# Will this change to a Trainium2 kernel pass its check?

The kernel runs 3 model parts in a row (tinyllama, hgrn, minicpm2) on the 8 cores of one Trainium2 chip. It is written with Tile and Bass and kept as a source tree under src/, which a build step joins into one file. The check builds it, runs it in the instruction-level simulator with the race detector on, and compares the outputs with a reference. The source before the change passes.

## The change

~~~diff
--- a/src/hgrn/plan.py
+++ b/src/hgrn/plan.py
@@ -2,7 +2,7 @@
 from src.hgrn.config import KT
 BUFFERS = [
     ("wg2", KT * 576 * 2, "upA", "gatesB"), ("wp2", KT * 256 * 2, "upA", "proj2B"),
-    ("wgu2", KT * 1024 * 2, "gatesA", "proj3"), ("wd2", 4 * 1536 * 2, "gatesB", "proj3"),
+    ("wgu2", KT * 1024 * 2, "gatesA", "proj3"), ("wd2", 4 * 1536 * 2, "gatesA", "proj3"),
     ("half_bias", 8, "in", "gatesB"), ("bias_o", 512, "in", "proj2B"), ("ones_row", 384, "in", "proj2B"),
     ("row3", 768, "gatesA", "gatesB", 2), ("gate_pre", 768, "gatesA", "gatesB", 2), ("gate_tanh", 768, "gatesA", "gatesB", 2),
     ("keep", 768, "gatesA", "gatesB", 4), ("leave", 768, "gatesA", "gatesB", 2), ("feed", 768, "gatesA", "gatesB", 4),
--- a/src/minicpm2/plan.py
+++ b/src/minicpm2/plan.py
@@ -4,8 +4,8 @@
 BUFFERS = [
     ("k_past", SEQS * BLOCKS * 64 * 2, "upA", "gatesB"), ("v_past", SEQS * BLOCKS * 64 * 2, "tail", "mix"),
     ("kT3", PAIRS * 642 * 2, "mid", "scores"),
-    ("wq3", KT * 320 * 2, "up2", "qkv3"), ("wp3", KT * 256 * 2, "up2", "proj3"),
-    ("wgu3", KT * 960 * 2, "tail", "up3"), ("wd3", 4 * 1536 * 2, "tail", "up3"),
+    ("wq3", KT * 320 * 2, "tail", "qkv3"), ("wp3", KT * 256 * 2, "qkv3", "proj3"),
+    ("wgu3", KT * 960 * 2, "qkv3", "up3"), ("wd3", 4 * 1536 * 2, "qkv3", "up3"),
     ("h3", KT * 24 * 2, "qkv3", "qkv3"), ("flat3", 1280, "qkv3", "qkv3"), ("angles3", 128, "in", "qkv3"),
     ("rot3", 1024, "qkv3", "qkv3", 3), ("turned3", 512, "qkv3", "qkv3"), ("new_v", 128, "in", "mix"),
     ("qz", 1880, "in", "scores"), ("own3", 48, "in", "mix"), ("spread3", 48, "mix", "mix"),
--- a/src/minicpm2/qkv.py
+++ b/src/minicpm2/qkv.py
@@ -26,15 +26,14 @@
     h, scale = gained(cx, cx["x3_all"], "minicpm2_g_a", "h3")
     ps = cx.bank([SEQS, 320], F32, (0,))
     for k in range(KT):
-        nc.tensor.matmul(ps[:], lhsT=h[:, k // 2, k % 2, :], rhs=w[:, k, :], start=k == 0, stop=k == KT - 1)
-    yield
+        last = nc.tensor.matmul(ps[:], lhsT=h[:, k // 2, k % 2, :], rhs=w[:, k, :], start=k == 0, stop=k == KT - 1)
+    yield last
     flat = cx.tile("flat3", [SEQS, 5, 2, 32], F32)
     nc.vector.tensor_scalar(out=flat[:], in0=ps[:].rearrange("t (h s e) -> t h s e", s=2, e=32), scalar1=scale[:], scalar2=None, op0=ALU.mult)
     nc.vector.tensor_copy(cx["new_v"][:SEQS], flat[:, 4].rearrange("t s e -> t (s e)"))
     turned = _rotate(cx, flat)
     yield
     _place(cx, turned)
-    yield
 def _rotate(cx, flat):
     nc, a = cx.nc, cx["angles3"]
     cos, sin = (a[:, i, :].unsqueeze(1).to_broadcast([SEQS, 4, 32]) for i in range(2))
--- a/src/schedule.py
+++ b/src/schedule.py
@@ -68,7 +68,7 @@
     some(up, 1)
     go(summed)
     go(up)
-    cx.stream.feed("wgu2")
+    cx.stream.feed("wgu2", "wd2")
     go(gates.run(cx, A, (0, 1, 2, 3, 4)), scan.run(cx, A))
     down, projected = mlp1.down(cx, B, ANY), project2.run(cx, A, 6)
     some(down, 6)
@@ -84,9 +84,7 @@
     cx.stream.hold(some(up, 1))
     go(summed, scale)
     some(up, 1)
-    go(finish1.store(cx, A, 6))
     go(gates.run(cx, B, (0, 1, 2, 3, 4)))
-    cx.stream.feed("wd2", "wq3", "wp3")
     go(scan.run(cx, B))
     go(up, mlp2.down(cx, A, ANY))
     projected = project2.run(cx, B, 6)
@@ -96,16 +94,27 @@
     go(projected, turning)
     tail, scale = mlp2.up(cx, TAIL, B, ANY, early=True), mlp2.row(cx, B)
     cx.stream.hold(some(tail, 1))
-    cx.stream.feed("v_past", "wgu3", "wd3")
-    go(scale, tail, mlp2.down(cx, TAIL, ANY))
+    cx.stream.feed("wq3", "v_past")
+    go(scale, finish1.store(cx, A, 6), tail)
+    tail = mlp2.down(cx, TAIL, ANY)
+    some(tail, 2)
+    go(finish1.store(cx, B, 5), tail)
 def minicpm2(cx):
     body = (unit for stage in (mlp2.up(cx, BODY, B, (0, 1, 2)), mlp2.down(cx, BODY, (0, 1, 2))) for unit in stage)
-    go(finish2.reduce(cx, A, A, 6), finish1.store(cx, B, 5))
+    go(finish2.reduce(cx, A, A, 6))
+    some(body, 1)
     go(finish2.reduce(cx, TAIL, B, 6))
     some(body, 1)
-    for step in (qkv3.run(cx), scores.run(cx), mix.run(cx)):
-        for _ in step:
-            some(body, 1)
+    asking = qkv3.run(cx)
+    cx.stream.hold(some(asking, 1))
+    cx.stream.feed("wp3", "wgu3", "wd3")
+    some(body, 1)
+    go(asking)
+    for step, units in ((scores.run(cx), (1, 0)), (mix.run(cx), (0, 0))):
+        for count in units:
+            some(step, 1)
+            some(body, count)
+        go(step)
     go(body, finish2.store(cx, A, 2))
     go(project3.run(cx))
     go(finish2.reduce(cx, BODY, B, 2), finish2.store(cx, B, 0))
~~~

## Review

Nothing has been printed yet beyond the change itself, which moves buffer lifetimes in two plan.py files, weight feeds and stage orders in src/schedule.py. Which files make up src/, so that the placement of buffers and the stream of weights can be located?

~~~text
$ wc -l src/*
    1 src/NAME
  206 src/build.py
   33 src/common/arena.py
    6 src/common/chunks.py
   45 src/common/consts.py
   27 src/common/ctx.py
   53 src/common/exchange.py
   19 src/common/glu.py
    7 src/common/matmul.py
   52 src/common/norm.py
   42 src/common/residual.py
   14 src/common/softmax.py
   39 src/common/stream.py
   16 src/common/timeline.py
    6 src/common/transpose.py
   37 src/common/vectors.py
    9 src/common/weave.py
   13 src/hgrn/config.py
   23 src/hgrn/finish.py
   41 src/hgrn/gates.py
   32 src/hgrn/mlp.py
   39 src/hgrn/plan.py
   17 src/hgrn/project.py
   17 src/hgrn/scan.py
    8 src/main.py
   13 src/minicpm2/cache.py
   16 src/minicpm2/config.py
   22 src/minicpm2/finish.py
   39 src/minicpm2/mix.py
   29 src/minicpm2/mlp.py
   40 src/minicpm2/plan.py
   23 src/minicpm2/project.py
   58 src/minicpm2/qkv.py
   13 src/minicpm2/scores.py
  112 src/schedule.py
   58 src/tinyllama/attention.py
   14 src/tinyllama/config.py
   15 src/tinyllama/finish.py
   44 src/tinyllama/inputs.py
   53 src/tinyllama/mlp.py
   40 src/tinyllama/plan.py
   26 src/tinyllama/project.py
   53 src/tinyllama/qkv.py
 1470 total
~~~

The listing showed 43 files, 42 of them .py files, among them src/schedule.py with 112 lines, src/common/arena.py, src/common/stream.py and src/common/timeline.py. What does src/schedule.py do before the change, and which order of stages do the moved calls replace?

~~~text
$ cat -n src/schedule.py | sed -n '33,112p'
33	    inputs.load_small(cx)
34	    vectors.load(cx)
35	    consts.build(cx)
36	    qkv3.prepare(cx)
37	    cx.stream.feed("wo1")
38	    cx.stream.feed("wgu1", count=9)
39	    vectors.turn_first(cx)
40	def tinyllama(cx):
41	    qkv1.run(cx)
42	    vectors.turn(cx)
43	    gates.prepare(cx)
44	    attention.run(cx, {1: lambda: attention.send(cx, A), 2: lambda: attention.send(cx, B)})
45	    first, second = project1.run(cx, A, 0), project1.run(cx, B, 1)
46	    some(first, 1)
47	    some(second, 1)
48	    go(first)
49	    up, scale = mlp1.up_by_rows(cx, A), mlp1.row(cx, A)
50	    cx.stream.hold(some(up, 1))
51	    cx.stream.feed("wgu1", "wd1", "wg2", "wp2", "k_past")
52	    p1.pad_down(cx)
53	    go(second)
54	    some(up, 6)
55	    some(scale, 1)
56	    some(up, 3)
57	    go(scale)
58	    some(up, 4)
59	    scale, down = mlp1.row(cx, B), mlp1.down(cx, A, ANY)
60	    some(scale, 1)
61	    go(up)
62	    some(down, 1)
63	    go(scale, down)
64	def hgrn(cx):
65	    up, summed = mlp1.up(cx, B), finish1.reduce(cx, A, 6)
66	    some(up, 3)
67	    some(summed, 1)
68	    some(up, 1)
69	    go(summed)
70	    go(up)
71	    cx.stream.feed("wgu2")
72	    go(gates.run(cx, A, (0, 1, 2, 3, 4)), scan.run(cx, A))
73	    down, projected = mlp1.down(cx, B, ANY), project2.run(cx, A, 6)
74	    some(down, 6)
75	    some(projected, 1)
76	    some(down, 1)
77	    go(projected, down)
78	    turning = cache.turn(cx, lambda: cx.spare)
79	    cx.spare = (2, 3)
80	    some(turning, 6)
81	    summed, up, scale = finish1.reduce(cx, B, 6), mlp2.up(cx, A, A, (0, 1, 4, 5), early=True), mlp2.row(cx, A)
82	    some(summed, 1)
83	    some(scale, 1)
84	    cx.stream.hold(some(up, 1))
85	    go(summed, scale)
86	    some(up, 1)
87	    go(finish1.store(cx, A, 6))
88	    go(gates.run(cx, B, (0, 1, 2, 3, 4)))
89	    cx.stream.feed("wd2", "wq3", "wp3")
90	    go(scan.run(cx, B))
91	    go(up, mlp2.down(cx, A, ANY))
92	    projected = project2.run(cx, B, 6)
93	    some(projected, 1)
94	    cx.spare = (2, 3)
95	    some(turning, 3)
96	    go(projected, turning)
97	    tail, scale = mlp2.up(cx, TAIL, B, ANY, early=True), mlp2.row(cx, B)
98	    cx.stream.hold(some(tail, 1))
99	    cx.stream.feed("v_past", "wgu3", "wd3")
100	    go(scale, tail, mlp2.down(cx, TAIL, ANY))
101	def minicpm2(cx):
102	    body = (unit for stage in (mlp2.up(cx, BODY, B, (0, 1, 2)), mlp2.down(cx, BODY, (0, 1, 2))) for unit in stage)
103	    go(finish2.reduce(cx, A, A, 6), finish1.store(cx, B, 5))
104	    go(finish2.reduce(cx, TAIL, B, 6))
105	    some(body, 1)
106	    for step in (qkv3.run(cx), scores.run(cx), mix.run(cx)):
107	        for _ in step:
108	            some(body, 1)
109	    go(body, finish2.store(cx, A, 2))
110	    go(project3.run(cx))
111	    go(finish2.reduce(cx, BODY, B, 2), finish2.store(cx, B, 0))
112	    go(mlp3.up(cx), mlp3.down(cx), finish3.run(cx))
~~~

The listing showed src/common/stream.py with 39 lines, the likely place of feed and hold. How does feed place a weight in memory, and what does hold record to order the transfers?

~~~text
$ cat -n src/common/stream.py | sed -n '1,39p'
1	from concourse import mybir
2	from src.common.ctx import BF16
3	WINDOW = 2 << 20
4	class Stream:
5	    def __init__(self, cx, loads):
6	        self.cx, self.started, self.gate = cx, [], None
7	        self.loads = {name: (shape, pieces) for name, shape, pieces in loads}
8	        self.open = {}
9	    def feed(self, *names, count=None, queue=None):
10	        for name in names:
11	            if name not in self.open:
12	                shape, pieces = self.loads[name]
13	                self.open[name] = pieces(self.cx.ins, self.cx.tile(name, shape, BF16))
14	            todo = self.open[name]
15	            for _ in range(len(todo) if count is None else count):
16	                self._start(*todo.pop(0), queue)
17	    def hold(self, instruction):
18	        self.gate = instruction
19	    def _start(self, dst, src, queue=None):
20	        load, size = (queue or self.cx.nc.sync).dma_start(out=dst, in_=src), 2
21	        for n in dst.shape:
22	            size *= n
23	        flying = size
24	        for other, bytes in reversed(self.started):
25	            flying += bytes
26	            if flying > WINDOW:
27	                self._after(load, other, "window of the weight stream")
28	                break
29	        if self.gate is not None:
30	            self._after(load, self.gate, "held for an exchange")
31	            self.gate = None
32	        self.started.append((load, size))
33	    def _after(self, load, other, reason):
34	        how = mybir.DependencyInfo(mybir.DependencyClass.Sync, mybir.DependencyReason.DATA)
35	        self.cx.tc.add_manual_dep(load.ins, other.ins.name, how, reason=reason)
36	def ktiles(dst, src, chunk):
37	    src = src.rearrange("(kt p) n -> p kt n", p=128)
38	    n = src.shape[1]
39	    return [(dst[:, k : min(k + chunk, n)], src[:, k : min(k + chunk, n)]) for k in range(0, n, chunk)]
~~~

The listing showed src/common/arena.py with 33 lines, the likely place where buffers receive offsets. How are offsets chosen from the lifetimes in the plans, and is an overlap refused?

~~~text
$ cat -n src/common/arena.py | sed -n '1,33p'
1	import random
2	from src.common.timeline import STAGE
3	LIMIT = 207 * 1024
4	ALIGN = 64
5	TRIES = 400
6	def solve(buffers):
7	    rows = []
8	    for name, size, first, last, *slots in buffers:
9	        step, slots = -(-size // ALIGN) * ALIGN, slots[0] if slots else 1
10	        rows.append((step * slots, name, STAGE[first], STAGE[last], step, slots))
11	    assert len({r[1] for r in rows}) == len(rows), "two buffers share a name"
12	    tops = []
13	    for seed in range(TRIES):
14	        shuffle = random.Random(seed)
15	        weight = {r[1]: r[0] * (r[3] - r[2] + 2) * shuffle.uniform(0.4, 1.0) for r in rows}
16	        places, top = _place(sorted(rows, key=lambda r: (-weight[r[1]], r[1])))
17	        if top <= LIMIT:
18	            return places
19	        tops.append(top)
20	    raise AssertionError(f"no room: {min(tops)}; needed by stage {_needed(rows)}")
21	def _place(rows):
22	    placed, places = [], {}
23	    for total, name, first, last, step, slots in rows:
24	        at = 0
25	        for low, high in sorted((o, o + t) for o, t, f, l in placed if f <= last and first <= l):
26	            if at + total <= low:
27	                break
28	            at = max(at, high)
29	        placed.append((at, total, first, last))
30	        places[name] = (at, step, slots)
31	    return places, max(o + t for o, t, _, _ in placed)
32	def _needed(rows):
33	    return {stage: sum(r[0] for r in rows if r[2] <= n <= r[3]) for stage, n in STAGE.items()}
~~~

The three files showed the old stage order, a feed that gates only the first transfer after hold, and arena placement by sizes and stage ranges that fails when no try stays within 207*1024 or when two buffers share a name. Hazards: rows too full, stage names used outside their order, a gate given None or a wrong instruction. What stage numbers does timeline set?

~~~text
$ cat -n src/common/timeline.py | sed -n '1,16p'
1	NAMES = (
2	    "in", "qkv", "attn", "proj",
3	    "upA",
4	    "upB",
5	    "gatesA",
6	    "downB",
7	    "mid",
8	    "gatesB",
9	    "up2",
10	    "proj2B",
11	    "tail",
12	    "qkv3", "scores", "mix", "proj3",
13	    "up3", "fin3",
14	)
15	STAGE = {name: n for n, name in enumerate(NAMES)}
16	FIRST, LAST = NAMES[0], NAMES[-1]
~~~

The arena gives offsets from sizes and stage ranges and does not look at program order. How does ctx turn a tile name into memory?

~~~text
$ cat -n src/common/ctx.py | sed -n '1,27p'
1	from concourse import mybir
2	BF16, F32, I32 = mybir.dt.bfloat16, mybir.dt.float32, mybir.dt.int32
3	ALU, ACT = mybir.AluOpType, mybir.ActivationFunctionType
4	BANK = 2048
5	class Ctx:
6	    def __init__(self, tc, ins, outs, sbuf, psum, places):
7	        self.tc, self.nc, self.ins, self.outs = tc, tc.nc, ins, outs
8	        self.sbuf, self.psum, self.places = sbuf, psum, places
9	        self.live, self.turns = {}, {}
10	        self.pid = self.nc.sync.partition_id()
11	    def tile(self, name, shape, dtype, chunk=""):
12	        offset, step, slots = self.places[name]
13	        turn = self.turns.get(name, 0)
14	        self.turns[name] = turn + 1
15	        size = 2 if dtype == BF16 else 4
16	        for n in shape[1:]:
17	            size *= n
18	        assert size <= step, f"{name}: {size} bytes in a buffer of {step}"
19	        t = self.sbuf.tile(list(shape), dtype, offset=offset + (turn % slots) * step, name=f"{name}{turn}")
20	        self.live[name + chunk] = t
21	        return t
22	    def __getitem__(self, name):
23	        return self.live[name]
24	    def bank(self, shape, dtype, ring):
25	        turn = self.turns.get(ring, 0)
26	        self.turns[ring] = turn + 1
27	        return self.psum.tile(list(shape), dtype, offset=ring[turn % len(ring)] * BANK, name=f"bank{ring[turn % len(ring)]}")
~~~

The change adds a value to the first yield of qkv3.run and removes its last yield, and schedule.py hands the value of some to hold. What do src/common/weave.py lines 1 to 9 return for some when several units are run?

~~~text
$ cat -n src/common/weave.py | sed -n '1,9p'
1	def run(*stages):
2	    for stage in stages:
3	        for _ in stage:
4	            pass
5	def some(stage, units):
6	    out = None
7	    for _ in range(units):
8	        out = next(stage, None)
9	    return out
~~~

The reads gave the stage numbers (tail 12, qkv3 13) and showed PSUM ring rotation by turn and BODY on banks 0, 1, 2, sharing bank 0 with qkv3. Open: arena fit, tail-ending buffers under wgu3, wd3, wp3, bank order against body. What does tinyllama's plan end at tail?

~~~text
$ cat -n src/tinyllama/plan.py | sed -n '1,40p'
1	from src.common.stream import ktiles
2	from src.tinyllama.config import HIDDEN, KT
3	BUFFERS = [
4	    ("x", 12288, "in", "qkv"), ("x_own", 1536, "in", "proj"), ("junk", 1024, "in", "qkv", 2), ("h1", 12288, "in", "qkv"),
5	    ("sums1", 48, "in", "qkv"), ("gain1", 64, "in", "qkv"), ("gain_rows", 256, "in", "in"),
6	    ("wq", 8192, "in", "qkv"), ("wkv", 4096, "in", "qkv"), ("wo1", 8192, "in", "proj"),
7	    ("wgu1", KT * 2 * HIDDEN * 2, "in", "upB"), ("wd1", 24576, "upA", "downB"),
8	    ("angles", 768, "in", "qkv", 2), ("turned", 1536, "qkv", "attn", 2), ("row1", 1536, "qkv", "qkv"),
9	    ("raw_kv", 768, "qkv", "attn"), ("raw_q", 1536, "qkv", "attn"), ("rot", 1024, "attn", "attn", 6),
10	    ("qT", 1536, "qkv", "attn"), ("kT", 768, "qkv", "attn"), ("v", 384, "qkv", "attn"),
11	    ("p", 768, "attn", "attn", 5), ("pT", 768, "attn", "attn", 6),
12	    ("mixT", 768, "attn", "upA", 2), ("mix_all", 6144, "attn", "proj", 2),
13	    ("xn1", 1536, "proj", "mid", 2), ("xg1", 768, "proj", "upB", 2), ("xg1_all", 6144, "proj", "upB", 2),
14	    ("row2", 768, "upA", "upB", 2), ("hid1", 2304, "upA", "downB", 2),
15	    ("part1", 6144, "upA", "gatesB"), ("recv1", 6144, "upA", "mid"),
16	    ("y0", 768, "upB", "tail", 2), ("y0g", 768, "upB", "up2", 2), ("y0g_all", 6144, "upB", "gatesB"),
17	]
18	def _kv(ins, t):
19	    k, v = (ktiles(t[:, :, i * 64 : i * 64 + 64], ins[w], 8) for i, w in enumerate(("tinyllama_w_k", "tinyllama_w_v")))
20	    return [piece for pair in zip(k, v) for piece in pair]
21	def _gate_up(ins, t):
22	    gate, up, out = ins["tinyllama_w_gate"], ins["tinyllama_w_up"], []
23	    for k in range(0, KT, 4):
24	        rows = slice(k * 128, k * 128 + 512)
25	        out += ktiles(t[:, k : k + 4, 0:704], gate[rows], 4)
26	        out += ktiles(t[:, k : k + 4, 704:768], up[rows, 640:704], 4)
27	        out += ktiles(t[:, k : k + 4, 768:1408], up[rows, 0:640], 4)
28	    return out
29	def _down(ins, t):
30	    w = ins["tinyllama_w_down"]
31	    return ktiles(t[:, 0:5], w[0:640], 2) + [(t[0:64, 5], w[640:704])]
32	def pad_down(cx):
33	    cx.nc.gpsimd.memset(cx["wd1"][64:128, 5], 0.0)
34	LOADS = [
35	    ("wkv", [128, KT, 128], _kv),
36	    ("wq", [128, KT, 256], lambda ins, t: ktiles(t, ins["tinyllama_w_q"], 4)),
37	    ("wo1", [128, KT, 256], lambda ins, t: ktiles(t, ins["tinyllama_w_o"], 8)),
38	    ("wgu1", [128, KT, 2 * HIDDEN], _gate_up),
39	    ("wd1", [128, 6, 2048], _down),
40	]
~~~

Which units does mlp2.up and mlp2.down yield, which banks do they take in each unit, and what value does each yield carry?

~~~text
$ cat -n src/hgrn/mlp.py | sed -n '1,32p'
1	from src.common import glu, matmul, norm
2	from src.common.chunks import within
3	from src.common.ctx import BF16, F32
4	from src.hgrn.config import D, KT, OWNERS
5	def row(cx, whole):
6	    return norm.gathered_row(cx, cx["sums_allxg2" + whole.name][:OWNERS], whole.groups, D, "row4", (7,), whole.name)
7	def up(cx, part, whole, ring, early=False):
8	    x, w = cx["xg2_all" + whole.name], cx["wgu2"]
9	    tokens = within(part, whole)
10	    hid = cx.tile("hid2", [128, 4, part.n], BF16, part.name)
11	    ktiles = [(k, x[:, k // 2, (k % 2) * whole.n + tokens.start : (k % 2) * whole.n + tokens.stop]) for k in range(KT)]
12	    for i in range(4):
13	        ps = cx.bank([128, 2, part.n], F32, ring)
14	        for side, at in enumerate((i * 128, 512 + i * 128)):
15	            last = matmul.accumulate(cx, [(ps[:, side], lambda k, at=at: w[:, k, at : at + 128])], ktiles)
16	        if early and i == 0:
17	            yield last
18	        glu.gated_pair(cx, ps[:], cx["row4" + whole.name][:, tokens], hid[:, i, :])
19	        yield
20	def down(cx, part, ring):
21	    nc, hid, w, n = cx.nc, cx["hid2" + part.name], cx["wd2"], part.n
22	    out = cx.tile("part2", [128, 8, 2, n], BF16)
23	    nc.gpsimd.memset(out[:, OWNERS:], 0.0)
24	    for s in range(OWNERS):
25	        ps = cx.bank([128, 2, n], F32, ring)
26	        for m in range(2):
27	            at = s * 256 + m * 128
28	            matmul.accumulate(cx, [(ps[:, m], lambda k, at=at: w[:, k, at : at + 128])], [(k, hid[:, k, :]) for k in range(4)])
29	        (nc.scalar.copy if s % 2 else nc.vector.tensor_copy)(out[:, s], ps[:])
30	        yield
31	    recv = cx.tile("recv2", [128, 8, 2 * n], BF16, part.name)
32	    cx.exchange.scatter([(recv[:], out[:].rearrange("p s m t -> p s (m t)"), "R p S f -> S p R f")], part.name)
~~~

The change moves finish1.store for chunk A later in the order and for chunk B earlier. Which tiles does src/tinyllama/finish.py read and write in store and reduce?

~~~text
$ cat -n src/tinyllama/finish.py | sed -n '1,15p'
1	from src.common import residual
2	from src.common.ctx import ACT, BF16
3	def reduce(cx, chunk, bank):
4	    nc, n = cx.nc, chunk.n
5	    y = cx.tile("y0", [128, 2, n], BF16, chunk.name)
6	    residual.reduce_received(cx, cx["recv1" + chunk.name], cx["xn1" + chunk.name][:], y[:], (bank,))
7	    residual.gather_with_gain(cx, chunk, y[:], "hgrn_g_a", "y0g")
8	    sq = cx.tile("sq", [128, 2, n], BF16, "y0g" + chunk.name)
9	    nc.scalar.activation(out=sq[:], in_=y[:], func=ACT.Square)
10	    yield
11	    residual.send_sums(cx, chunk, "y0g")
12	    yield
13	def store(cx, chunk, bank):
14	    residual.store(cx, cx["y0" + chunk.name], chunk, cx.outs[0], 8, (bank,))
15	    yield
~~~

The change runs scores.run by single units before go exhausts it. Which banks and yields does src/minicpm2/scores.py have, and which tiles does it read?

~~~text
$ cat -n src/minicpm2/scores.py | sed -n '1,13p'
1	from src.common import softmax
2	from src.common.ctx import BF16, F32
3	from src.minicpm2.config import PAIRS, ROWS
4	def run(cx):
5	    nc, kT, qz = cx.nc, cx["kT3"], cx["qz"]
6	    ps = cx.bank([ROWS, 1024], F32, (2,))
7	    for lo, hi in ((0, 512), (512, 641)):
8	        for j in range(PAIRS):
9	            nc.tensor.matmul(ps[:, lo:hi], lhsT=qz[:, 72 * j : 72 * j + 72], rhs=kT[:, j, lo:hi], start=j == 0, stop=j == PAIRS - 1)
10	    yield
11	    p = cx.tile("p3", [ROWS, 642], BF16)
12	    softmax.normalise(cx, p[:, 0:641], softmax.exponents(cx, ps[:, 0:641], p[:, 0:641]))
13	    yield
~~~

The reads showed y0 ending at tail, and body units taking banks 0, 1, 2 in turn. Open: tail's early bank is held across the store on bank 6. How many ANY banks does src/tinyllama/mlp.py take?

~~~text
$ cat -n src/tinyllama/mlp.py | sed -n '1,53p'
1	from src.common import glu, matmul, norm
2	from src.common.ctx import ALU, BF16, F32
3	from src.tinyllama.config import D, KT
4	def _tiles(i):
5	    return [(0, 640)] if i == 5 else [(0, i * 128), (1, 768 + i * 128)]
6	def row(cx, chunk):
7	    return norm.gathered_row(cx, cx["sums_allxg1" + chunk.name][:], chunk.groups, D, "row2", (7,), chunk.name)
8	def _hidden(cx, chunk):
9	    hid = cx.tile("hid1", [128, 6, chunk.n], BF16, chunk.name)
10	    cx.nc.gpsimd.memset(hid[64:128, 5, :], 0.0)
11	    return hid
12	def _gated(cx, i, ps, row, hid):
13	    if i == 5:
14	        glu.gated_split(cx, ps[:, 0], row[:], hid[0:64, 5, :])
15	    else:
16	        glu.gated_pair(cx, ps[:], row[:], hid[:, i, :])
17	def up_by_rows(cx, chunk):
18	    x, w, n = cx["xg1_all" + chunk.name], cx["wgu1"], chunk.n
19	    hid = _hidden(cx, chunk)
20	    banks = [cx.bank([128, 2, n], F32, (i,)) for i in range(6)]
21	    for k in range(KT):
22	        rhs = x[:, k // 2, (k % 2) * n : (k % 2) * n + n]
23	        for i in range(6):
24	            tiles = _tiles(i)
25	            for side, at in tiles:
26	                start, stop = k == 0 and side == 0, k == KT - 1 and side == tiles[-1][0]
27	                last = cx.nc.tensor.matmul(banks[i][:, side], lhsT=w[:, k, at : at + 128], rhs=rhs, start=start, stop=stop)
28	        yield last
29	    for i in range(6):
30	        _gated(cx, i, banks[i], cx["row2" + chunk.name], hid)
31	def up(cx, chunk):
32	    x, w, n = cx["xg1_all" + chunk.name], cx["wgu1"], chunk.n
33	    hid = _hidden(cx, chunk)
34	    ktiles = [(k, x[:, k // 2, (k % 2) * n : (k % 2) * n + n]) for k in range(KT)]
35	    for i in range(6):
36	        ps = cx.bank([128, 2, n], F32, (6, 0, 1, 2, 3, 4, 5))
37	        for side, at in _tiles(i):
38	            matmul.accumulate(cx, [(ps[:, side], lambda k, at=at: w[:, k, at : at + 128])], ktiles)
39	        _gated(cx, i, ps, cx["row2" + chunk.name], hid)
40	        yield
41	def down(cx, chunk, ring):
42	    nc, hid, w, n = cx.nc, cx["hid1" + chunk.name], cx["wd1"], chunk.n
43	    part = cx.tile("part1", [128, 8, 2, n], BF16)
44	    for s in range(8):
45	        ps = cx.bank([128, 2, n], F32, ring)
46	        for m in range(2):
47	            at = s * 256 + m * 128
48	            for k in range(6):
49	                nc.tensor.matmul(ps[:, m], lhsT=w[:, k, at : at + 128], rhs=hid[:, k, :], start=k == 0, stop=k == 5)
50	        (nc.scalar.copy if s % 2 else nc.vector.tensor_copy)(part[:, s], ps[:])
51	        yield
52	    recv = cx.tile("recv1", [128, 8, 2 * n], BF16, chunk.name)
53	    cx.exchange.scatter([(recv[:], part[:].rearrange("p s m t -> p s (m t)"), "R p S f -> S p R f")], chunk.name)
~~~

mlp.py showed down taking 8 ring banks per chunk. The banks and the gate are closed. The shuffled arena search is open. Does the changed kernel pass?

## Verdict

1. The change feeds wd2 at gatesA, moves wq3 to tail and wp3, wgu3, wd3 to qkv3, delays finish1.store for A, runs it earlier for B, and spaces body units by hand.
2. Banks: two mlp1.down runs take 8 ANY banks each and mlp2.down A takes 6 (mlp.py 44, hgrn/mlp.py 24). Turn 22 of 7 gives bank 1 to tail's early unit, so store A's bank 6 is clear. Tail's down units before store B finish their copies before yielding.
3. Body turns 0 and 1 precede qkv3's bank 0, turn 2 takes bank 2 while bank 0 is held, and turn 3 takes bank 0 while scores holds bank 2 onward. Mix gets no body unit.
4. Gate: some returns the last qkv3 matmul, written before the wp3 feed, so this gate makes the first wp3 load wait for an earlier instruction.
5. Bytes: y0 ends at tail and store B runs in tail, before wp3, wgu3 and wd3 are fed. wd2 follows go(up), the last use of wgu1 (upB).
6. Open: the arena search must fit fuller downB rows. Offsets were not computed. A fit is likely, so passing weighs most.

Forecast: passes.

## The check

~~~text
tile_stack_tinyllama_hgrn_minicpm2.py: 41 modules, 1314 lines
Relative error of output 0 in the simulator: 4.647e-03
Relative error of output 1 in the simulator: 6.339e-03
Relative error of output 2 in the simulator: 6.566e-03
1 passed
~~~

## What the pass rests on

The check printed one pass with three relative errors between 4.6e-03 and 6.6e-03. The bank choice for the body unit between the qkv3 matmuls and the read of flat looks decisive. On which engines does src/common/glu.py gated_pair read the body bank?

~~~text
$ cat -n src/common/glu.py | sed -n '1,19p'
1	from src.common.ctx import ACT, ALU, BF16, F32
2	def silu_scaled(cx, ps, scale, out):
3	    nc, (rows, n) = cx.nc, ps.shape
4	    pre = cx.tile("pre", [128, n], F32)
5	    nc.vector.tensor_tensor(out=pre[:rows], in0=ps, in1=scale, op=ALU.mult)
6	    nc.scalar.activation(out=out, in_=pre[:rows], func=ACT.Silu)
7	def gated_pair(cx, ps, scale, out):
8	    nc, n = cx.nc, ps.shape[2]
9	    pre, side = cx.tile("pre", [128, 2, n], F32), cx.tile("side", [128, n], BF16)
10	    nc.vector.tensor_tensor(out=pre[:], in0=ps, in1=scale.unsqueeze(1).to_broadcast([128, 2, n]), op=ALU.mult)
11	    nc.scalar.activation(out=side[:], in_=pre[:, 0], func=ACT.Silu)
12	    nc.vector.tensor_tensor(out=out, in0=side[:], in1=pre[:, 1], op=ALU.mult)
13	def gated_split(cx, ps, scale, out):
14	    nc, n = cx.nc, ps.shape[1]
15	    pre, lift, side = cx.tile("pre", [64, n], F32), cx.tile("lift", [64, n], BF16), cx.tile("side", [64, n], BF16)
16	    nc.vector.tensor_tensor(out=pre[:], in0=ps[0:64], in1=scale[0:64], op=ALU.mult)
17	    nc.scalar.activation(out=side[:], in_=pre[:], func=ACT.Silu)
18	    nc.vector.tensor_tensor(out=lift[:], in0=ps[64:128], in1=scale[64:128], op=ALU.mult)
19	    nc.vector.tensor_tensor(out=out, in0=side[:], in1=lift[:], op=ALU.mult)
~~~

Which lines does src/schedule.py now hold around the body units and qkv3?

~~~text
$ cat -n src/schedule.py | sed -n '90,121p'
90	    projected = project2.run(cx, B, 6)
91	    some(projected, 1)
92	    cx.spare = (2, 3)
93	    some(turning, 3)
94	    go(projected, turning)
95	    tail, scale = mlp2.up(cx, TAIL, B, ANY, early=True), mlp2.row(cx, B)
96	    cx.stream.hold(some(tail, 1))
97	    cx.stream.feed("wq3", "v_past")
98	    go(scale, finish1.store(cx, A, 6), tail)
99	    tail = mlp2.down(cx, TAIL, ANY)
100	    some(tail, 2)
101	    go(finish1.store(cx, B, 5), tail)
102	def minicpm2(cx):
103	    body = (unit for stage in (mlp2.up(cx, BODY, B, (0, 1, 2)), mlp2.down(cx, BODY, (0, 1, 2))) for unit in stage)
104	    go(finish2.reduce(cx, A, A, 6))
105	    some(body, 1)
106	    go(finish2.reduce(cx, TAIL, B, 6))
107	    some(body, 1)
108	    asking = qkv3.run(cx)
109	    cx.stream.hold(some(asking, 1))
110	    cx.stream.feed("wp3", "wgu3", "wd3")
111	    some(body, 1)
112	    go(asking)
113	    for step, units in ((scores.run(cx), (1, 0)), (mix.run(cx), (0, 0))):
114	        for count in units:
115	            some(step, 1)
116	            some(body, count)
117	        go(step)
118	    go(body, finish2.store(cx, A, 2))
119	    go(project3.run(cx))
120	    go(finish2.reduce(cx, BODY, B, 2), finish2.store(cx, B, 0))
121	    go(mlp3.up(cx), mlp3.down(cx), finish3.run(cx))
~~~

glu.py lines 10 and 12 put the multiplies of gated_pair on DVE, and schedule.py lines 107 to 112 leave one body unit between the qkv3 matmuls and flat. With one more body unit ahead, does the unit between take bank 0, which qkv3 still holds, and does the build find a cycle?

The two body units ahead of qkv3 leave ring (0, 1, 2) at turn 2, so the unit between the qkv3 matmuls and the read of flat takes bank 2. One more unit ahead moves it to turn 3, which is bank 0. Its matmul then waits for flat's DVE read of qkv3's bank 0, while the glu multiply of that same unit stands ahead of flat on DVE and waits for the matmul. Tile's scheduler should find this cycle at the build.

~~~diff
--- a/src/schedule.py
+++ b/src/schedule.py
@@ -105,6 +105,7 @@
     some(body, 1)
     go(finish2.reduce(cx, TAIL, B, 6))
     some(body, 1)
+    some(body, 1)
     asking = qkv3.run(cx)
     cx.stream.hold(some(asking, 1))
     cx.stream.feed("wp3", "wgu3", "wd3")
~~~

Deadlock is likely at the build: Tile's scheduler should stop with a PE matmul of mlp2.up at src/hgrn/mlp.py line 15 waiting for bank 0, held until the DVE instruction that writes flat in src/minicpm2/qkv.py.

~~~text
tile_stack_tinyllama_hgrn_minicpm2.py: 41 modules, 1315 lines
E   concourse.bass_interp.DeadlockException: Deadlock detected!
E   Tile m_full0_3675 (needed by I-3678, InstRemoteDMABroadcastHostgenTriggerAnt from src/common/exchange.py:30) is waiting for a slot of tag 'offset=65536 bytes=384 bufs=1 align_bytes=32' of pool 'arena' (bufs=1); live tiles on the bytes of that tag's free slots: kT30_1818.
E   Tile m_half0_3676 (needed by I-3678, InstRemoteDMABroadcastHostgenTriggerAnt from src/common/exchange.py:30) is waiting for a slot of tag 'offset=65920 bytes=448 bufs=1 align_bytes=32' of pool 'arena' (bufs=1); live tiles on the bytes of that tag's free slots: kT30_1818.
E   Tile bank0_3406 (needed by I-3407, InstMatmult from src/common/matmul.py:6) is waiting for a slot of tag 'offset=0 bytes=2048 bufs=1 align_bytes=32' of pool 'banks' (bufs=1); all of that tag's slots are held by bank0_3382.
E   If the tiles on a line above must be live at the same time, raise bufs= for their tag or give some of them another tag.
E   If tiles on the same bytes must be live at the same time, give one of them other bytes, for example with offset= or a larger ring window.
Core 0 deadlocked waiting for tile slot m_full0_3675 (space=SB, bytes=49152, tag=Some("offset=65536 bytes=384 bufs=1 align_bytes=32_arena_95")) in I-3678
Core 0 deadlocked waiting for tile slot m_half0_3676 (space=SB, bytes=57344, tag=Some("offset=65920 bytes=448 bufs=1 align_bytes=32_arena_95")) in I-3678
Core 0 deadlocked waiting for tile slot bank0_3406 (space=PSUM, bytes=262144, tag=Some("offset=0 bytes=2048 bufs=1 align_bytes=32_banks_98")) in I-3407
(cores stuck: [0]; every core's waits and its program are in check.log)
1 failed
~~~

## Why

In the changed src/schedule.py two body units precede qkv3, so the unit between the qkv3 matmuls and the DVE instruction writing flat takes bank 2 of ring (0, 1, 2) while qkv3's ps has bank 0; this version passed. With one more unit ahead, the unit between takes bank 0, and Tile's scheduler stopped at the build: a matmul from src/common/matmul.py line 6 waited for bank 0, held by bank0_3382, likely qkv3's ps. The unit's multiply in src/common/glu.py line 10 needs that matmul and is written ahead of flat on DVE, which closes the cycle. The runs do not isolate the arena placement or the moved stores.

In these versions, a body unit written between the qkv3 matmuls and flat held on bank 2 and failed on bank 0.

Read before the verdict: src/schedule.py:33-112, src/common/stream.py:1-39, src/common/arena.py:1-33, src/common/timeline.py:1-16, src/common/ctx.py:1-27, src/common/weave.py:1-9, src/tinyllama/plan.py:1-40, src/hgrn/mlp.py:1-32, src/tinyllama/finish.py:1-15, src/minicpm2/scores.py:1-13, src/tinyllama/mlp.py:1-53.
